# Will this change to a Trainium2 kernel pass its check?

The kernel runs 3 model parts in a row (sana, mpt1b, qwenmoe) on the 8 cores of one Trainium2 chip. It is written with Tile and Bass and kept as a source tree under src/, which a build step joins into one file. The check builds it, runs it in the instruction-level simulator with the race detector on, and compares the outputs with a reference. The source before the change passes.

## The change

~~~diff
--- a/src/common/project.py
+++ b/src/common/project.py
@@ -1,4 +1,3 @@
-from src.common.ticks import wait
 def project(pe, out, lhs, rhs, rows, more=(), meanwhile=(), soon=()):
     n = len(rows)
     for k, r in enumerate(rows):
@@ -18,11 +17,4 @@
     for j, (a, b) in enumerate(more):
         last = pe.matmul(out[0:32], a, b, start=False, stop=j == len(more) - 1)
     return last
-def warm_up(e, c, n):
-    pe = e.nc.tensor
-    bank = e.acc.take(pe)
-    wait(pe, (e.dve, c.made))
-    for _ in range(n):
-        last = pe.matmul(bank.f32[:, 0:128], c.ident[:], c.ones[:], start=True, stop=True)
-    bank.free = ((e.pe, e.pe.mark(last)),)
 
--- a/src/sana/order.py
+++ b/src/sana/order.py
@@ -1,4 +1,3 @@
-from src.common.project import warm_up
 from src.mpt1b import columns, prepare as mprep
 from src.sana import down, inputs, mix, oproj, prepare, qkv, state, up
 ORDER = (1, 2, 3, 0)
@@ -8,14 +7,13 @@
     head = lambda n, t, *calls: A.__setitem__((n, t), qkv.head_columns(e, c, p, n, t, T[t], calls))
     normed = lambda t: N.__setitem__(t, inputs.normed(e, c, p, t))
     ready = lambda t: T.__setitem__(t, inputs.turned(e, c, p, k.gains, t, N[t]))
-    warm_up(e, c, 64)
     normed(0), k.gains.turn(e, c), normed(1)
     ready(0), ready(1), normed(2), head("k", 0), head("k", 1)
-    k.more.turn(e, c)
-    G = prepare.make_G(e, p, k.more)
     ready(2), normed(3), head("k", 2), head("v", 0), head("v", 1, lambda: ready(3))
     mprep.load_up(e, m, k.ins, 0, 8, [(e.dve, N[3])])
     head("v", 2), head("k", 3), head("v", 3)
+    k.more.turn(e, c)
+    G = prepare.make_G(e, p, k.more)
     here = {}
     divided = lambda t: N.__setitem__(t, state.divided(e, p, t, [A["q", t], ksum]))
     turned = lambda t: qT.__setitem__(t, state.queries(e, c, p, t, N[t]))
--- a/src/schedule.py
+++ b/src/schedule.py
@@ -29,8 +29,9 @@
         self.m, self.q = MptPlan(e, self.shelf, p.mine), QwenPlan(e)
         self.q.ident16 = self.c.ident[0:16, 0:16]
         prepare.first_loads(e, p, ins, self.gains)
+        prepare.late_loads(e, p, ins)
+        e.stream.wait(e.nc.gpsimd, "s_v")
         self.more.load(e, p.more_rows, p.more_ends, "pool")
-        prepare.late_loads(e, p, ins)
         here = Slices(e.nc, e.nc.gpsimd)
         mprep.small_loads(e, self.m, ins, here)
         prepare.small_loads(e, p, ins, here)
~~~

## Review

The diff moves the load of more behind late_loads and a new wait for s_v in src/schedule.py, and drops warm_up. From that hunk: which order of loads stands in lines 29 to 38 of src/schedule.py?

~~~text
$ cat -n src/schedule.py | sed -n '1,75p'
1	from contextlib import ExitStack
2	from src.common.arena import Shelf
3	from src.common.consts import Consts
4	from src.common.env import Env
5	from src.common.gains import Gains
6	from src.common.outputs import Home, Spread
7	from src.mpt1b import down, order as mpt1b, prepare as mprep, up
8	from src.mpt1b.plan import Plan as MptPlan
9	from src.qwenmoe import oproj, order as qwenmoe, prepare as qprep, tokens
10	from src.qwenmoe.plan import Plan as QwenPlan
11	from src.sana import order as sana, prepare
12	from src.sana.loads import Slices
13	from src.sana.plan import Plan as SanaPlan
14	FIRST = ("sana_g_a", "sana_b_a")
15	MORE = ("sana_g_m", "sana_b_m", "mpt1b_g_a", "mpt1b_g_m", "qwenmoe_g_a")
16	class Stack:
17	    ROOTS = "natural_log_exp_and_others"
18	    def __init__(self, tc, es, ins):
19	        self.ins, self.e = ins, Env(tc, es)
20	        self.shelf = Shelf(self.e.arena, "S")
21	        self.y0, self.y2 = Home(self.e, "y0", [128, 4 * 280]), Spread(self.e, "y2")
22	        self.y1 = [Spread(self.e, f"y1_{i}") for i in range(2)]
23	    def start(self):
24	        e, ins = self.e, self.ins
25	        e.nc.scalar.preload_act_table_set(self.ROOTS)
26	        self.c = Consts(e, self.shelf)
27	        self.gains, self.more = (Gains(e, self.shelf, n, [(v, ins[v]) for v in vs], l) for n, vs, l in (("gains", FIRST, 0), ("more_gains", MORE, 6)))
28	        p = self.p = SanaPlan(e, self.shelf)
29	        self.m, self.q = MptPlan(e, self.shelf, p.mine), QwenPlan(e)
30	        self.q.ident16 = self.c.ident[0:16, 0:16]
31	        prepare.first_loads(e, p, ins, self.gains)
32	        self.more.load(e, p.more_rows, p.more_ends, "pool")
33	        prepare.late_loads(e, p, ins)
34	        here = Slices(e.nc, e.nc.gpsimd)
35	        mprep.small_loads(e, self.m, ins, here)
36	        prepare.small_loads(e, p, ins, here)
37	        mprep.load_attention(e, self.m, ins)
38	        prepare.clear(e, p)
39	        mprep.start(e, self.m)
40	    def first(self):
41	        self.x2 = mpt1b.attention(self, sana.tail(self, sana.attention(self)))
42	    def second(self):
43	        y = mpt1b.mlp_tiles(self, *self.x2)
44	        self.tokens = tokens.handed_over(self.e, self.c, self.q, self.m.y1, y)
45	        mpt1b.home(self, 0, y)
46	        self.y0.finish()
47	    def third(self):
48	        e, c, m, q = self.e, self.c, self.m, self.q
49	        qprep.load_values(e, q, self.ins, [])
50	        qprep.load_out(e, q, self.ins, [])
51	        e.nc.scalar.preload_act_table_set(self.ROOTS)
52	        s, h = qwenmoe.Steps(self, self.tokens), up.turned(e, c, m, 1, self.H[1])
53	        here = down.parts(e, m, 1, h, [[], [s.project], [], [s.query, s.score]])
54	        h = up.turned(e, c, m, 2, self.H[2])
55	        self.part = down.parts(e, m, 2, h, [[s.soften], [s.weigh], [s.mix, lambda: mpt1b.last(self, 1, here)], []])
56	        self.y2.send(q.y2_all[:], q.y2[:], [oproj.output(e, c, q, s.here)])
57	        self.y1[0].finish()
58	        self.y2.finish()
59	    def fourth(self):
60	        mpt1b.last(self, 2, self.part)
61	        self.y1[1].finish()
62	        self.e.exchange.finish()
63	def store_y0(tc, k, out):
64	    y0, q = out[:, :].rearrange("(t p) d -> p t d", p=128), tc.nc.sync
65	    with tc.If(q.partition_id() == 0):
66	        for r in range(8):
67	            part = k.y0.buf[r - 1, :, :].rearrange("p (t n) -> p t n", t=4) if r else k.p.y0[:]
68	            q.dma_start(out=y0[:, :, 256 * r:256 * r + 256], in_=part[:, :, 0:256])
69	            q.dma_start(out=y0[:, :, 2048 + 24 * r:2072 + 24 * r], in_=part[:, :, 256:280])
70	def section(tc, k, name, body):
71	    nc, done, end, loads = tc.nc, {}, tc.alloc_semaphore(f"end_{name}"), tc.alloc_semaphore(f"loads_{name}")
72	    with tc.tile_critical(name=name, done=done):
73	        block = nc.cur_bb.bb
74	        first = len(block.instructions)
75	        body()
~~~

Lines 31 to 36 of src/schedule.py showed first_loads, then more.load with "pool", then late_loads, then Slices on gpsimd. From these names, what do first_loads, late_loads, make_G and small_loads in src/sana/prepare.py issue, on which queues, and into which tiles?

~~~text
$ cat -n src/sana/prepare.py | sed -n '1,75p'
1	from src.common.consts import ALU
2	from src.common.ticks import wait
3	from src.sana.loads import Slices, columns, matrix, mix_order, part, row
4	def first_loads(e, p, I, gains):
5	    nc, put = e.nc, e.stream.put
6	    cuts = e.cuts = Slices(nc, nc.sync)
7	    xs = I["sana_x"][:, :].rearrange("(t p) d -> p t d", p=128)
8	    mat = lambda m: put(f"s_{m}", matrix(p.w[m], I[f"sana_w_{m}"], cuts.heads)
9	                        + [(p.w[m][96:97, 16, :], I[f"sana_b_{m}"][cuts.heads].unsqueeze(0))], piece=1024)
10	    tile = lambda t: put(f"x{t}", [(p.x[:, t, :], xs[:, t, :])], piece=8192)
11	    tile(0), gains.load(e, p.gain_rows, p.gain_ends, "sp"), tile(1), mat("k"), tile(2), mat("v"), tile(3), mat("q")
12	def late_loads(e, p, I):
13	    zero = e.dve.mark(e.nc.vector.memset(p.w["o"][0:64, 14, :], 0.0))
14	    p.zero = e.dve, zero
15	    e.stream.put("s_o", mix_order(p.w["o"], I["sana_w_o"], e.cuts, 0)[0], [p.zero])
16	    for m in ("mup", "mdown"):
17	        e.stream.put(f"s_{m}", part(p.w[m], I[f"sana_w_{m}"], e.cuts, 0))
18	def small_loads(e, p, I, here):
19	    put = lambda name, pairs, after=(): e.stream.put(name, pairs, after, queue="pool")
20	    put("s_b_out", [x for i, m in enumerate(("o", "mup")) for x in row(p.b_out[:, i, :], I[f"sana_b_{m}"], here)])
21	    put("s_xo", columns(p.xo, I["sana_x"], here) + row(p.gm[:], I["sana_g_m"], here))
22	    (_, wide), (main, narrow) = (mix_order(p.w["o"], I["sana_w_o"], here, i) for i in range(2))
23	    put("s_o_rest", main + wide + narrow, [p.zero])
24	    put("s_mup_rest", part(p.w["mup"], I["sana_w_mup"], here, 1))
25	    bias = [(p.w["mdown"][96:97, 16, at:at + n], I["sana_b_mdown"][cols].unsqueeze(0)) for cols, at, n in here.parts]
26	    put("s_mdown_rest", part(p.w["mdown"], I["sana_w_mdown"], here, 1) + bias)
27	def make_G(e, p, gains):
28	    g, pool = e.nc.gpsimd, e.pool
29	    g.memset(p.own[:], 1.0)
30	    m = pool.mark(g.memset(p.G[:], 0.0))
31	    wait(g, (pool, m))
32	    zero = (pool, m)
33	    m = pool.mark(g.affine_select(out=p.own[:], in_=p.own[:], compare_op=ALU.is_ge, fill=0.0, base=0, pattern=[[-12, 8]], channel_multiplier=1))
34	    wait(g, (pool, m))
35	    m = pool.mark(g.affine_select(out=p.own[:], in_=p.own[:], compare_op=ALU.is_ge, fill=0.0, base=11, pattern=[[12, 8]], channel_multiplier=-1))
36	    wait(g, (pool, m))
37	    blank = pool.mark(g.memset(p.pick[:], 0.0))
38	    m = gains.spread(e, p.G, "sana_g_m", g, pool, zero)
39	    for k in (16, 17):
40	        g.tensor_scalar(out=p.G[0:96, k, 0:8], in0=p.own[0:96, :], scalar1=gains.column("sana_g_m", k, 96), scalar2=None, op0=ALU.mult)
41	    i, j = gains.col["sana_b_m"], gains.tail["sana_b_m"]
42	    g.tensor_copy(p.G[:, 0:16, 8], gains.b[:, i:i + 16])
43	    g.tensor_copy(p.G[0:96, 16:18, 8], gains.b[0:96, j:j + 2])
44	    wait(g, (pool, blank))
45	    m = pool.mark(g.memset(p.pick[:, 8:9], 1.0))
46	    return pool, m
47	def clear(e, p):
48	    v, none = e.nc.vector, (e.dve, 0)
49	    for md in p.md:
50	        v.memset(md[:], 0.0)
51	    for t in range(4):
52	        v.memset(p.xt[4 + t][96:97, 16, :], 1.0)
53	    p.one = {}
54	    p.xn_free, p.xc_free, p.hid_free = ([none] * 2 for _ in range(3))
~~~

src/sana/prepare.py lines 4 to 26 showed which stream names go to which queue and that late_loads and small_loads pass through e.stream.put. From that call and the new e.stream.wait in the diff: how are counts and semaphores kept in src/common/stream.py, and what does wait need of "s_v"?

~~~text
$ cat -n src/common/stream.py | sed -n '1,60p'
1	from src.common.ticks import wait
2	DEPTH = 8
3	class Queue:
4	    def __init__(self, tc, engine, name, depth=DEPTH):
5	        self.engine, self.turn = engine, 0
6	        self.ring = [[tc.alloc_semaphore(f"{name}{i}"), 0] for i in range(depth)]
7	    def next(self):
8	        slot = self.ring[self.turn % len(self.ring)]
9	        self.turn += 1
10	        if slot[1]:
11	            self.engine.wait_ge(*slot)
12	        return slot
13	class Stream:
14	    def __init__(self, tc):
15	        nc = tc.nc
16	        self.queues = {"sp": Queue(tc, nc.sync, "load"), "pool": Queue(tc, nc.gpsimd, "small", 4)}
17	        self.landed = {}
18	    def put(self, name, pairs, after=(), queue="sp", piece=512):
19	        q = self.queues[queue]
20	        slot = q.next()
21	        wait(q.engine, *after)
22	        for out, in_ in pairs:
23	            q.engine.dma_start(out=out, in_=in_, max_dma_last_dim=piece).then_inc(slot[0], 16)
24	            slot[1] += 16
25	        self.landed[name] = tuple(slot)
26	    def wait(self, engine, *names):
27	        for name in names:
28	            engine.wait_ge(*self.landed[name])
~~~

src/common/stream.py lines 26 to 28 showed that wait takes the ring semaphore and count that the put for "s_v" recorded, and lines 7 to 12 that the ring of 8 is reused after a wait on its own count. Now, from more.load, k.more.turn and make_G in the diff: what do load and turn of Gains issue and wait for?

~~~text
$ cat -n src/common/gains.py | sed -n '1,60p'
1	from src.common.consts import BF, F32, P
2	from src.common.ticks import wait
3	class Gains:
4	    def __init__(self, e, shelf, name, vectors, last):
5	        self.name, self.vectors = name, vectors
6	        n = self.n = 16 * len(vectors)
7	        long = self.long = [name for name, x in vectors if x.shape[0] > 2048]
8	        self.col = {name: 16 * i for i, (name, _) in enumerate(vectors)}
9	        self.tail = {name: n + 2 * i for i, name in enumerate(long)}
10	        cols = n + 2 * len(long)
11	        self.f, self.b = shelf.put(f"{name}_f", [P, cols], F32, 0, last), shelf.put(f"{name}_b", [P, cols], BF, 0, 3)
12	    def load(self, e, rows, ends, queue):
13	        self.rows, self.ends = rows, ends
14	        e.stream.put(self.name, [(rows[self.col[m]:self.col[m] + 16, :], x[0:2048].rearrange("(k p) -> k p", p=P)) for m, x in self.vectors]
15	                     + [(ends[:, i, :], dict(self.vectors)[m][2048:2240].unsqueeze(0)) for i, m in enumerate(self.long)], queue=queue)
16	    def turn(self, e, c):
17	        pe, v, n, long, rows, ends = e.nc.tensor, e.nc.vector, self.n, self.long, self.rows, self.ends
18	        e.stream.wait(pe, self.name)
19	        wait(pe, (e.dve, c.made))
20	        main, rest = e.turns.take(pe), e.side.take(pe)
21	        pe.transpose(main.bf16[:, 0:n], rows[:], c.ident[0:n, 0:n])
22	        for i in range(len(long)):
23	            for j in range(2):
24	                at = 2 * i + j
25	                last = pe.matmul(rest.f32[0:96, at:at + 1], ends[:, i, :].rearrange("o (p j) -> o p j", j=2)[:, :, j], c.ones[0:1, 0:1], start=True, stop=True)
26	        wait(v, (e.pe, e.pe.mark(last)))
27	        for out in (self.b, self.f):
28	            v.tensor_copy(out[:, 0:n], main.bf16[:, 0:n])
29	            self.made = e.dve.mark(v.tensor_copy(out[0:96, n:n + 2 * len(long)], rest.f32[0:96, 0:2 * len(long)]))
30	        main.free = rest.free = ((e.dve, self.made),)
31	    def column(self, name, k, rows=P):
32	        i = self.col[name] + k if k < 16 else self.tail[name] + k - 16
33	        return self.f[0:rows, i:i + 1]
34	    def spread(self, e, G, name, engine, tick, start):
35	        wait(engine, start, (e.dve, self.made))
36	        flat = G[:].rearrange("p k c -> p (k c)")[:, 0:520].rearrange("p (r x) -> p r x", x=65)
37	        i = self.col[name]
38	        src = self.b[:, i:i + 16].rearrange("p (r j) -> p r j", j=2)
39	        for j in range(2):
40	            m = tick.mark(engine.tensor_copy(flat[:, :, 32 * j], src[:, :, j]))
41	        return m
~~~

src/common/gains.py lines 16 to 30 showed that turn has pe read rows and ends after a stream wait, and takes e.turns and e.side. Lines 32 of src/schedule.py and 11 of src/sana/prepare.py name p.more_rows, p.more_ends and p.gain_rows. Following the SanaPlan import, where does src/sana/plan.py place them, and who lies on the same bytes?

~~~text
$ cat -n src/sana/plan.py | sed -n '1,75p'
1	from src.common.arena import Shelf
2	from src.common.consts import BF, F32, P
3	from src.sana.config import COLS, D, HEADS, KT, N_HEADS, TILES
4	class Plan:
5	    def __init__(self, e, small):
6	        a = e.arena
7	        self.w = {m: a.place(f"sw_{m}", "D", at, [P, KT, HEADS], BF, 0, 0) for m, at in (("q", 0), ("v", 10368), ("k", 47616))}
8	        self.x = a.place("sx", "D", 20736, [P, TILES, D], BF, 0, 0)
9	        self.xn = [a.place(f"sxn{i}", "D", 38656 + 4480 * i, [P, D], BF, 0, 0) for i in range(2)]
10	        self.w |= {m: a.place(f"sw_{m}", "W", 10080 * i, [P, KT, COLS], BF, 0, 2) for i, m in enumerate(("o", "mup", "mdown"))}
11	        self.xt = [a.place(f"xt{i}", "XT", 4608 * i, [P, KT, P], BF, 0, 2) for i in range(8)]
12	        s = Shelf(a, "E")
13	        self.b_out = s.put("sb_out", [1, 2, COLS], BF, 0, 2)
14	        self.xo = s.put("sxo", [P, TILES, COLS], BF, 0, 2)
15	        self.gm = s.put("sgm", [P, COLS], BF, 0, 2)
16	        self.rest = [s.put(f"srest{i}", [16, 2, P], BF, 1, 2) for i in range(4)]
17	        self.G = s.put("sG", [P, KT, 32], BF, 0, 2)
18	        self.own = s.put("sown", [P, 8], F32, 0, 2)
19	        self.pick = s.put("spick", [1, 32], BF, 0, 2)
20	        self.gw = s.put("sgw", [P, COLS], BF, 0, 2)
21	        self.stat = [s.put(f"sstat{i}", [P, 8], F32, 0, 2) for i in range(4)]
22	        self.tmp = [s.put(f"stmp{i}", [P, 8], F32, 0, 2) for i in range(4)]
23	        self.stats = [s.put(f"sstats{i}", [P, 8, 8], F32, 0, 2) for i in range(4)]
24	        self.md = [s.put(f"smd{i}", [P, P], BF, 0, 2) for i in range(4)]
25	        t = Shelf(a, "E", s.offset)
26	        self.kN, self.vN, self.qd = (t.put(f"s{m}N", [P, TILES, HEADS], BF, 0, 1) for m in ("k", "v", "qd"))
27	        self.qN = t.put("sqN", [P, TILES, HEADS], F32, 0, 1)
28	        self.qT = t.put("sqT", [P, TILES, 3, P], BF, 0, 1)
29	        self.bd = t.put("sbd", [P, 3, P], BF, 1, 1)
30	        self.ksum, self.prod = (t.put(f"s{m}", [P, HEADS], F32, 1, 1) for m in ("ksum", "prod"))
31	        self.den = t.put("sden", [P, TILES, N_HEADS], F32, 1, 1)
32	        self.gain_rows, self.gain_ends = t.put("sgain_rows", [32, P], BF, 0, 0), t.put("sgain_ends", [1, 2, 192], BF, 0, 0)
33	        self.more_rows, self.more_ends = t.put("smore_rows", [80, P], BF, 0, 0), t.put("smore_ends", [1, 2, 192], BF, 0, 0)
34	        self.bn = [t.put(f"sbn{i}", [P, 5, 6], F32, 0, 0) for i in range(2)]
35	        t = Shelf(a, "E", s.offset)
36	        self.x2 = t.put("sx2", [P, TILES, COLS], F32, 2, 2)
37	        self.xc = [t.put(f"sxc{i}", [P, COLS], BF, 2, 2) for i in range(2)]
38	        self.hid = [t.put(f"shid{i}", [P, COLS], BF, 2, 2) for i in range(2)]
39	        self.rows = [t.put(f"srows{i}", [P, P], BF, 2, 2) for i in range(4)]
40	        self.mine = [small.put(f"mine{i}", [P, 2, P], BF, 1, 3 if i else 4) for i in range(4)]
41	        self.y0 = small.put("y0", [P, TILES, COLS], BF, 2, 4)
~~~

src/sana/plan.py lines 32 to 33 give gain_rows, gain_ends, more_rows and more_ends separate places on one shelf in phase 0, so the later turn shares no bytes there in that phase. From the second hunk, which calls in src/sana/order.py stand between the old and the new place of turn and make_G, and who uses G?

~~~text
$ cat -n src/sana/order.py | sed -n '1,70p'
1	from src.common.project import warm_up
2	from src.mpt1b import columns, prepare as mprep
3	from src.sana import down, inputs, mix, oproj, prepare, qkv, state, up
4	ORDER = (1, 2, 3, 0)
5	def attention(k):
6	    e, c, p, m = k.e, k.c, k.p, k.m
7	    T, A, qT, N = {}, {}, {}, {}
8	    head = lambda n, t, *calls: A.__setitem__((n, t), qkv.head_columns(e, c, p, n, t, T[t], calls))
9	    normed = lambda t: N.__setitem__(t, inputs.normed(e, c, p, t))
10	    ready = lambda t: T.__setitem__(t, inputs.turned(e, c, p, k.gains, t, N[t]))
11	    warm_up(e, c, 64)
12	    normed(0), k.gains.turn(e, c), normed(1)
13	    ready(0), ready(1), normed(2), head("k", 0), head("k", 1)
14	    k.more.turn(e, c)
15	    G = prepare.make_G(e, p, k.more)
16	    ready(2), normed(3), head("k", 2), head("v", 0), head("v", 1, lambda: ready(3))
17	    mprep.load_up(e, m, k.ins, 0, 8, [(e.dve, N[3])])
18	    head("v", 2), head("k", 3), head("v", 3)
19	    here = {}
20	    divided = lambda t: N.__setitem__(t, state.divided(e, p, t, [A["q", t], ksum]))
21	    turned = lambda t: qT.__setitem__(t, state.queries(e, c, p, t, N[t]))
22	    mixed = lambda t: here.__setitem__(t, mix.mixed(e, p, t, [bd, qT[t]]))
23	    a, b, c4, d = ORDER
24	    head("q", a)
25	    bd, ksum = state.states(e, c, p, [A["k", 3], A["v", 3]])
26	    divided(a)
27	    head("q", b, lambda: turned(a))
28	    divided(b)
29	    head("q", c4, lambda: mixed(a), lambda: turned(b))
30	    divided(c4)
31	    head("q", d, lambda: mixed(b), lambda: turned(c4))
32	    divided(d)
33	    k.phase0 = [e.pe.at()]
34	    e.stream.wait(e.nc.tensor, "s_b_out")
35	    mixed(c4)
36	    k.gw = up.fold_up(e, p, [G])
37	    turned(d)
38	    mixed(d)
39	    return here
40	def tail(k, here):
41	    e, c, p, m = k.e, k.c, k.p, k.m
42	    e.stream.wait(e.nc.vector, "s_xo", "m_own")
43	    C, x2, M, H, hid, x = {}, {}, {}, {}, {}, {}
44	    send = lambda t: x2.__setitem__(t, oproj.send_residual(e, c, p, t, C[t]))
45	    for t, before in zip(ORDER, (None, *ORDER)):
46	        C[t] = oproj.residual(e, c, p, t, here[t], [] if before is None else [lambda: send(before)])
47	    send(ORDER[-1])
48	    k.alibi = mprep.alibi(e, m, k.phase0)
49	    M = {t: up.merged(e, c, p, t, x2[t]) for t in ORDER[:2]}
50	    sent = lambda t: hid.__setitem__(t, up.send_hidden(e, c, p, t, H[t]))
51	    for t, before in zip(ORDER, (None, *ORDER)):
52	        H[t] = up.hidden(e, c, p, t, x2[t], k.gw, M[t], [] if before is None else [lambda: sent(before)])
53	        if t == ORDER[1]:
54	            e.nc.scalar.preload_act_table_set(k.ROOTS)
55	            M |= {t: up.merged(e, c, p, t, x2[t]) for t in ORDER[2:]}
56	    Ga = mprep.make_G(e, m, k.more, "mpt1b_g_a", [])
57	    gone = lambda t: x.__setitem__(t, columns.send(e, c, m, t, m.xT[t], C[t]))
58	    for i, (t, before) in enumerate(zip(ORDER, (None, *ORDER))):
59	        y = down.output(e, c, p, t, hid[t], [lambda: sent(ORDER[-1])] if before is None else [lambda: gone(before - 1)])
60	        mprep.load_up(e, m, k.ins, 8 + 2 * i, 10 + 2 * i, [e.pe.at()])
61	        if t:
62	            C[t - 1] = columns.centred(e, m, t - 1, p.y0[:, t, 0:256], y)
63	    e.nc.scalar.preload_act_table_set(k.ROOTS)
64	    k.free_sana = [e.pe.at(), e.act.at(), e.dve.at(), *(s.at() for s in e.exchange.sent)]
65	    k.gw_qkv = mprep.fold(e, m, "qkv", [Ga])
66	    return x
~~~

Lines 16 to 18 of src/sana/order.py lie between the places; fold_up takes G at line 36. Hazards open: bank rotation in acc, turns and side; a wait lost with warm_up or the move; counts on the load rings; the new gpsimd wait blocking. From turn's takes, where are banks made, taken and freed, and who names c.made?

~~~text
$ grep -rnE 'class Banks|def take|Banks\(|(acc|turns|side)\.take|\.free = |warm_up|c\.made|self\.made =' src
src/mpt1b/down.py:13:        bank = e.acc.take(pe)
src/mpt1b/down.py:20:        bank.free = ((tick, k),)
src/mpt1b/down.py:29:    bank = e.acc.take(pe)
src/mpt1b/down.py:35:    bank.free = ((e.dve, k),)
src/mpt1b/mix.py:4:    bank = e.acc.take(pe)
src/mpt1b/mix.py:15:    bank.free = ((e.act, k),)
src/mpt1b/columns.py:15:    bank.free = ((e.act, k),)
src/mpt1b/up.py:14:        bank = e.acc.take(pe)
src/mpt1b/up.py:22:        bank.free = ((e.act, k),)
src/mpt1b/up.py:31:    bank.free = ((e.dve, k),)
src/mpt1b/scores.py:9:    bank = e.side.take(nc.tensor)
src/mpt1b/scores.py:15:    bank.free = ((e.dve, k),)
src/mpt1b/scores.py:25:    bank.free = ((tick, k),)
src/mpt1b/prepare.py:58:        bank = e.side.take(nc.tensor)
src/mpt1b/prepare.py:63:        bank.free = ((e.dve, k),)
src/mpt1b/qkv.py:10:    bank = e.acc.take(pe)
src/mpt1b/qkv.py:18:    bank.free = ((e.act, k),)
src/mpt1b/qkv.py:22:    bank = e.acc.take(pe)
src/mpt1b/qkv.py:27:    bank.free = ((e.dve, k),)
src/mpt1b/qkv.py:36:    bank.free = ((e.dve, k),)
src/mpt1b/oproj.py:9:    bank = e.acc.take(nc.tensor)
src/mpt1b/oproj.py:14:    bank.free = ((e.dve, k),)
src/qwenmoe/tokens.py:11:    bank.free = ((e.dve, k),)
src/qwenmoe/tokens.py:21:    bank = e.side.take(nc.tensor)
src/qwenmoe/tokens.py:28:    bank.free = ((e.act, a),)
src/qwenmoe/tokens.py:36:    qk, val = e.acc.take(pe), e.acc.take(pe)
src/qwenmoe/tokens.py:44:    qk.free, val.free = ((e.dve, a),), ((e.dve, b),)
src/qwenmoe/mix.py:6:    bank = e.side.take(pe)
src/qwenmoe/mix.py:18:    bank.free = ((e.dve, k),)
src/qwenmoe/rope.py:29:    bank.free = ((e.dve, a),)
src/qwenmoe/soften.py:23:    bank.free = ((e.dve, k),)
src/qwenmoe/scores.py:7:    bank = e.side.take(pe)
src/qwenmoe/scores.py:15:    bank.free = ((e.dve, k),)
src/qwenmoe/scores.py:19:    bank = e.side.take(pe)
src/qwenmoe/scores.py:27:    bank.free = ((e.dve, k),)
src/qwenmoe/prepare.py:25:    bank = e.turns.take(pe)
src/qwenmoe/prepare.py:31:    bank.free = ((tick, k),)
src/qwenmoe/oproj.py:8:    bank = e.acc.take(pe)
src/qwenmoe/oproj.py:16:    bank.free = ((e.dve, k),)
src/sana/down.py:9:    bank = e.acc.take(nc.tensor)
(76 lines in all)
~~~

The grep stopped at 40 of 76 lines and showed neither where banks are made nor c.made; that stays open. A further hazard from lines 14 to 17 of src/sana/order.py: load_up waits for N[3], which stood after turn and now stands before it. In src/mpt1b/prepare.py, what does load_up write, on which queue, and what do small_loads and load_attention issue?

~~~text
$ cat -n src/mpt1b/prepare.py | sed -n '1,70p'
1	from src.common.consts import ALU, P
2	from src.common.project import column_sums
3	from src.common.ticks import wait
4	from src.mpt1b.config import COLS, HIDDEN, HIDE, ROWS, SCALE, T
5	def rows_of(dst, w):
6	    return (dst, w[:, :].rearrange("(k p) n -> p k n", p=P))
7	def small_loads(e, m, I, cuts):
8	    here = cuts.parts[0][0]
9	    e.stream.put("m_own", [(m.own[:, i, :], I[f"mpt1b_{g}"][here].unsqueeze(0).to_broadcast((P, COLS))) for i, g in enumerate(("g_a", "g_m"))]
10	                 + [(m.slope_bf[:], I["mpt1b_slope"][:].unsqueeze(0).to_broadcast((P, 2)))], queue="pool")
11	def load_attention(e, m, I):
12	    for i, n in enumerate("qkv"):
13	        e.stream.put(f"m_{n}", [rows_of(m.w_qkv[:, :, COLS * i:COLS * i + COLS], I[f"mpt1b_w_{n}"])])
14	def load_out(e, m, I, after):
15	    e.stream.put("m_o", [rows_of(m.w_o[:], I["mpt1b_w_o"])], after)
16	def load_up(e, m, I, first, last, after):
17	    m.up_loads.append(f"m_up{first}")
18	    e.stream.put(m.up_loads[-1], [(m.w_up[:, i, :], I["mpt1b_w_up"][P * i:P * i + P, :]) for i in range(first, last)], after)
19	def load_down(e, m, I, k, after):
20	    m.down_loads.append(f"m_down{k}")
21	    e.stream.put(m.down_loads[-1], [(m.w_down[:, k, :], I["mpt1b_w_down"][P * k:P * k + P, :])], after)
22	def start(e, m):
23	    v, none = e.nc.vector, (e.dve, 0)
24	    for md in m.md:
25	        k = e.dve.mark(v.memset(md[:], 0.0))
26	    m.md_free, m.up_loads, m.down_loads = [(e.dve, k)] * 3, [], []
27	    m.xc_free, m.qkN_free, m.hid_free, m.hidT_free, m.part_free = ([none] * 2 for _ in range(5))
28	    m.p_free, m.pT_free = [none] * 2, [none] * 2
29	def alibi(e, m, ready):
30	    g, v = e.nc.gpsimd, e.nc.vector
31	    wait(g, *ready)
32	    a = e.pool.mark(g.iota(m.gap[:], pattern=[[1, T]], base=-256, channel_multiplier=-1, allow_small_or_imprecise_dtypes=True))
33	    b = e.pool.mark(g.memset(m.hide[:], 0.0))
34	    wait(g, (e.pool, b))
35	    b = e.pool.mark(g.affine_select(out=m.hide[:], in_=m.hide[:], compare_op=ALU.is_ge, fill=HIDE, base=0, pattern=[[-1, P]], channel_multiplier=1))
36	    e.stream.wait(v, "m_own")
37	    wait(v, (e.pool, b), *ready)
38	    k = e.dve.mark(v.tensor_scalar(out=m.slope[:, 2:4], in0=m.slope_bf[:], scalar1=1.0 / SCALE, scalar2=None, op0=ALU.mult))
39	    wait(v, (e.dve, k))
40	    for h in range(2):
41	        k = e.dve.mark(v.tensor_scalar(out=m.bias[:, h, :], in0=m.gap[:], scalar1=m.slope[:, 2 + h:3 + h], scalar2=None, op0=ALU.mult))
42	    wait(v, (e.dve, k))
43	    for h in range(2):
44	        k = e.dve.mark(v.tensor_tensor(out=m.bias[:, h, 256:T], in0=m.bias[:, h, 256:T], in1=m.hide[:], op=ALU.add))
45	    return e.dve, k
46	def make_G(e, m, gains, name, free):
47	    g, pool = e.nc.gpsimd, e.pool
48	    wait(g, *free)
49	    zero = pool.mark(g.memset(m.G[:], 0.0))
50	    return pool, gains.spread(e, m.G, name, g, pool, (pool, zero))
51	def fold(e, m, which, ready):
52	    nc = e.nc
53	    w, gw, n, names = (m.w_qkv, m.gw_qkv, 3 * COLS, ("m_q", "m_k", "m_v")) if which == "qkv" else (m.w_up, m.gw_up, HIDDEN, m.up_loads)
54	    e.stream.wait(nc.tensor, *names)
55	    wait(nc.tensor, *ready)
56	    for lo in range(0, n, 512):
57	        hi = min(n, lo + 512)
58	        bank = e.side.take(nc.tensor)
59	        out = bank.f32[:, 0:hi - lo]
60	        last = e.pe.mark(column_sums(nc.tensor, out, m.G, lambda k: w[:, k, lo:hi], ROWS))
61	        wait(nc.vector, (e.pe, last))
62	        k = e.dve.mark(nc.vector.tensor_copy(gw[:, lo:hi], out))
63	        bank.free = ((e.dve, k),)
64	    m.G_read = e.pe, last
65	    return e.dve, k
~~~

src/mpt1b/prepare.py lines 16 to 18 show load_up writing m.w_up[:, first:last] on the stream's default queue once N[3] is reached, and lines 11 to 13 show load_attention passing no marks of its own to wait for. From these and the "E" shelf of src/sana/plan.py: which tiles does src/mpt1b/plan.py place, in which region, offset and phases?

~~~text
$ grep -rnE 'place\(|put\(|Shelf\(|for i, m in|offset' src/mpt1b/plan.py
8:        self.w_qkv = a.place("mw_qkv", "M", 0, [P, KT, 3 * COLS], BF, 0, 3)
9:        self.w_o = a.place("mw_o", "M", 24576, [P, KT, COLS], BF, 0, 3)
10:        self.w_up = a.place("mw_up", "D", 20736, [P, KT, HIDDEN], BF, 1, 5)
11:        self.w_down = a.place("mw_down", "E", 0, [P, HT, D], BF, 3, 6)
12:        self.xT = [a.place(f"mxT{t}", "XT", 4608 * (5 + t), [P, KT, P], BF, 3, 3) for t in range(TILES)]
13:        self.x2T = [a.place(f"mx2T{t}", "XT", 4608 * (5 + t), [P, KT, P], BF, 4, 4 + t // 2) for t in range(TILES)]
14:        self.mixT = [a.place(f"mmixT{t}", "XT", 4608 * (1 + t), [P, KT, P], BF, 3, 3 + t // 2) for t in range(TILES)]
15:        self.got = [a.place(f"mgot{t}", "XT", 4608 * (1 + t), [P, 8, COLS], BF, 4 + t // 2, 5 + t) for t in range(TILES)]
16:        self.y1_all = [a.place(f"y1_all{t}", "XT", 4608 * i, [P, 8, COLS], BF, 5 + t, 6 + t // 2) for t, i in enumerate((5, 1, 7))]
17:        self.part = [a.place(f"mpart{i}", "XT", 4608 * 4 * i, [P, D], BF, 4, 6) for i in range(2)]
18:        s, end = Shelf(a, "D", 8192), Shelf(a, "D", 53504)
19:        self.qkN = [s.put(f"mqkN{i}", [P, 2 * COLS], BF, 3, 3) for i in range(2)]
20:        self.vN = s.put("mvN", [P, TILES, COLS], BF, 3, 3)
21:        self.qkT = s.put("mqkT", [P, 4, T], BF, 3, 3)
22:        self.s = [s.put(f"ms{h}", [P, T], F32, 3, 3) for h in range(2)]
23:        self.p = [s.put(f"mp{h}", [P, T], BF, 3, 3) for h in range(2)]
24:        self.bias = end.put("mbias", [P, 2, T], F32, 1, 3)
25:        self.pT = [x.put(f"mpT{h}", [P, T], BF, 3, 3) for h, x in enumerate((s, end))]
26:        self.gap, self.hide = (a.place(f"m{n}", "D", 8192 + at, [P, w], F32, 1, 1) for n, at, w in (("gap", 0, T), ("hide", 1536, P)))
27:        s = Shelf(a, "D", 8192)
28:        self.hid = [s.put(f"mhid{i}", [P, HIDDEN], BF, 4, 6) for i in range(2)]
29:        self.hidT = [s.put(f"mhidT{i}", [P, HT, P], BF, 4, 6) for i in range(2)]
31:        self.x2 = s.put("mx2", [P, TILES, COLS], F32, 3, 7)
32:        self.y1 = s.put("my1", [P, TILES, COLS], BF, 5, 7)
33:        self.xc = [s.put(f"mxc{i}", [P, COLS], BF, 2, 3 + i) for i in range(2)]
34:        self.own = s.put("mown", [P, 2, COLS], BF, 0, 4)
35:        self.slope_bf = s.put("mslope_bf", [P, 2], BF, 0, 2)
36:        self.slope = s.put("mslope", [P, 4], F32, 0, 2)
37:        self.stat = [s.put(f"mstat{i}", [P, 8], F32, 2, 3 + i // 5) for i in range(2 * TILES)]
38:        self.stats = [s.put(f"mstats{i}", [P, 8, 8], F32, 2, LAST[i]) for i in range(2 * TILES)]
39:        self.tmp = [s.put(f"mtmp{i}", [P, 8], F32, 2, LAST[i]) for i in range(2 * TILES)]
40:        self.red = [s.put(f"mred{h}", [P, 8], F32, 3, 3) for h in range(2)]
41:        self.md = [s.put(f"mmd{i}", [P, P], BF, 0, 4 + i // 2) for i in range(TILES)]
42:        self.rows = [s.put(f"mrows{i}", [P, P], BF, 2, LAST[i]) for i in range(2 * TILES)]
43:        self.G = s.put("mG", [P, 17, 32], BF, 0, 3)
44:        s = Shelf(a, "W", 24576)
45:        self.gw_qkv = s.put("mgw_qkv", [P, 3 * COLS], BF, 3, 3)
46:        self.gw_up = s.put("mgw_up", [P, HIDDEN], BF, 3, 5)
~~~

src/mpt1b/plan.py line 10 puts mw_up at D 20736, the offset of sx, and line 11 puts mw_down on E in phases 3 to 6; the gain rows lie on E, so load_up's N[3] wait guards no byte of theirs. Open from the earlier grep: in src/common/banks.py, how does take wait, and what happens when a bank is untaken or unfreed?

~~~text
$ cat -n src/common/banks.py | sed -n '1,60p'
1	from src.common.consts import BF, F32
2	from src.common.ticks import wait
3	class Bank:
4	    def __init__(self, nc, es, i):
5	        self.t = es.enter_context(nc.psum_tensor(f"bank{i}", [128, 512], F32))
6	        self.free = ()
7	    @property
8	    def f32(self):
9	        return self.t[:]
10	    @property
11	    def bf16(self):
12	        return self.t[:].bitcast(BF)
13	class Ring:
14	    def __init__(self, banks):
15	        self.banks, self.i = list(banks), 0
16	    def take(self, pe):
17	        bank = self.banks[self.i % len(self.banks)]
18	        self.i += 1
19	        wait(pe, *bank.free)
20	        return bank
~~~

src/common/banks.py lines 16 to 20 show take waiting only for the bank's last recorded free, with no check that the former taker has freed it. From that and from p.own, p.pick and p.G in make_G: in src/sana, where are banks taken and freed, and which lines use those three tiles, the pool tick or c.made?

~~~text
$ grep -rnE '\.take\(|\.free = |\.free, |p\.(own|pick|G)\b|e\.pool|c\.made|gains\.|def (head_columns|turned|normed)' src/sana
src/sana/down.py:9:    bank = e.acc.take(nc.tensor)
src/sana/down.py:14:    bank.free = ((e.dve, m),)
src/sana/mix.py:7:    bank = e.side.take(pe)
src/sana/mix.py:15:    bank.free = ((e.act, m),)
src/sana/inputs.py:5:def normed(e, c, p, t):
src/sana/inputs.py:18:def turned(e, c, p, gains, t, ready):
src/sana/inputs.py:22:        bank = e.wide.take(pe)
src/sana/inputs.py:28:        wait(eng, (e.pe, m), (e.dve, gains.made))
src/sana/inputs.py:32:            g, b = gains.column("sana_g_a", k, r), gains.column("sana_b_a", k, r)
src/sana/inputs.py:37:        bank.free = ((tick, tick.mark(last)),)
src/sana/order.py:12:    normed(0), k.gains.turn(e, c), normed(1)
src/sana/state.py:7:    bank, total = e.side.take(pe), e.side.take(pe)
src/sana/state.py:14:    total.free = ((e.act, a),)
src/sana/state.py:20:    wait(v, (e.pe, e.pe.mark(last)), (e.dve, c.made))
src/sana/state.py:24:    bank.free = ((e.dve, m),)
src/sana/state.py:43:    bank.free = ((e.dve, m),)
src/sana/columns.py:11:    bank.free = ((tick, m),)
src/sana/up.py:12:    bank = e.side.take(nc.tensor)
src/sana/up.py:14:    last = column_sums(nc.tensor, out, p.G, lambda k: p.w["mup"][:, k, :], ROWS, [(p.pick[:], p.b_out[:, 1, :])])
src/sana/up.py:17:    bank.free = ((e.dve, m),)
src/sana/up.py:25:    bank = e.acc.take(nc.tensor)
src/sana/up.py:34:    bank.free = ((e.act, m),)
src/sana/prepare.py:11:    tile(0), gains.load(e, p.gain_rows, p.gain_ends, "sp"), tile(1), mat("k"), tile(2), mat("v"), tile(3), mat("q")
src/sana/prepare.py:28:    g, pool = e.nc.gpsimd, e.pool
src/sana/prepare.py:29:    g.memset(p.own[:], 1.0)
src/sana/prepare.py:30:    m = pool.mark(g.memset(p.G[:], 0.0))
src/sana/prepare.py:33:    m = pool.mark(g.affine_select(out=p.own[:], in_=p.own[:], compare_op=ALU.is_ge, fill=0.0, base=0, pattern=[[-12, 8]], channel_multiplier=1))
src/sana/prepare.py:35:    m = pool.mark(g.affine_select(out=p.own[:], in_=p.own[:], compare_op=ALU.is_ge, fill=0.0, base=11, pattern=[[12, 8]], channel_multiplier=-1))
src/sana/prepare.py:37:    blank = pool.mark(g.memset(p.pick[:], 0.0))
src/sana/prepare.py:38:    m = gains.spread(e, p.G, "sana_g_m", g, pool, zero)
src/sana/prepare.py:40:        g.tensor_scalar(out=p.G[0:96, k, 0:8], in0=p.own[0:96, :], scalar1=gains.column("sana_g_m", k, 96), scalar2=None, op0=ALU.mult)
src/sana/prepare.py:41:    i, j = gains.col["sana_b_m"], gains.tail["sana_b_m"]
src/sana/prepare.py:42:    g.tensor_copy(p.G[:, 0:16, 8], gains.b[:, i:i + 16])
src/sana/prepare.py:43:    g.tensor_copy(p.G[0:96, 16:18, 8], gains.b[0:96, j:j + 2])
src/sana/prepare.py:45:    m = pool.mark(g.memset(p.pick[:, 8:9], 1.0))
src/sana/qkv.py:5:def head_columns(e, c, p, m, t, ready, meanwhile=()):
src/sana/qkv.py:10:    bank = e.acc.take(nc.tensor)
src/sana/qkv.py:20:    bank.free = (mark,)
src/sana/oproj.py:12:    bank = e.acc.take(nc.tensor)
src/sana/oproj.py:19:    bank.free = ((e.dve, m),)
~~~

That grep showed head_columns taking e.acc at src/sana/qkv.py:10, inputs.turned taking e.wide at line 22, and p.G and p.pick used outside prepare.py at src/sana/up.py:14; p.own was not seen elsewhere in src/sana. Dropping warm_up shifts acc. From e.wide and e.acc: does src/common show rings sharing banks, and who sets made or waits on gpsimd?

~~~text
$ grep -rnE 'Ring\(|Bank\(|banks|self\.(acc|side|turns|wide)|def wait|def mark|wait_ge|gpsimd|self\.made|meanwhile|soon' src/common
src/common/outputs.py:15:        g = self.e.nc.gpsimd
src/common/outputs.py:28:        g = self.e.nc.gpsimd
src/common/outputs.py:36:        g = self.e.nc.gpsimd
src/common/outputs.py:43:        g = self.e.nc.gpsimd
src/common/arena.py:16:        self.nc, self.placed, self.made = nc, [], []
src/common/arena.py:30:        self.made.append(self.nc.alloc_sbuf_tensor_at(name, list(shape), dtype, offset=self.base + lo))
src/common/arena.py:31:        return self.made[-1]
src/common/gains.py:29:            self.made = e.dve.mark(v.tensor_copy(out[0:96, n:n + 2 * len(long)], rest.f32[0:96, 0:2 * len(long)]))
src/common/gains.py:30:        main.free = rest.free = ((e.dve, self.made),)
src/common/gains.py:35:        wait(engine, start, (e.dve, self.made))
src/common/banks.py:14:    def __init__(self, banks):
src/common/banks.py:15:        self.banks, self.i = list(banks), 0
src/common/banks.py:17:        bank = self.banks[self.i % len(self.banks)]
src/common/stream.py:11:            self.engine.wait_ge(*slot)
src/common/stream.py:16:        self.queues = {"sp": Queue(tc, nc.sync, "load"), "pool": Queue(tc, nc.gpsimd, "small", 4)}
src/common/stream.py:26:    def wait(self, engine, *names):
src/common/stream.py:28:            engine.wait_ge(*self.landed[name])
src/common/project.py:2:def project(pe, out, lhs, rhs, rows, more=(), meanwhile=(), soon=()):
src/common/project.py:5:        for call in {n - 12: soon, n - 6: meanwhile}.get(k, ()):
src/common/consts.py:14:        zero = pool.mark(nc.gpsimd.memset(self.identf[:], 0.0))
src/common/consts.py:15:        wait(nc.gpsimd, (pool, zero))
src/common/consts.py:16:        self.ready = pool.mark(nc.gpsimd.affine_select(
src/common/consts.py:23:        self.made = dve.mark(nc.vector.tensor_copy(self.ident[:], self.identf[:]))
src/common/consts.py:24:        wait(nc.vector, (dve, self.made))
src/common/consts.py:27:            self.made = dve.mark(nc.vector.memset(self.blocks[s, s], 1.0))
src/common/env.py:2:from src.common.banks import Bank, Ring
src/common/env.py:11:        banks = self.banks = [Bank(self.nc, es, i) for i in range(8)]
src/common/env.py:12:        self.acc = Ring(banks[0:4])
src/common/env.py:13:        self.turns = Ring(banks[4:6])
src/common/env.py:14:        self.side = Ring(banks[6:8])
src/common/env.py:15:        self.wide = Ring(banks[4:8])
src/common/env.py:20:        return [t[:] for t in (*self.arena.made, *(b.t for b in self.banks), *self.others) if t.name in names]
src/common/exchange.py:4:        self.tc, self.g = tc, tc.nc.gpsimd
src/common/ticks.py:4:    def mark(self, inst, by=1):
src/common/ticks.py:10:def wait(engine, *marks):
src/common/ticks.py:13:            engine.wait_ge(tick.sem, n)
~~~

The last lines answer the ring question: src/common/env.py:12 to 15 give acc banks 0 to 3, and wide shares banks 4 to 7 with turns and side; project.py lists no gpsimd wait. Consts sets made on the vector engine. Left unread: head_columns's whole body and section after line 75. Does the check agree that the moved turn, the lost warm-up and the new wait are harmless?

## Verdict

1. The change drops warm_up, moves more.turn and make_G behind head("v", 3), and puts late_loads and a gpsimd wait for s_v before more.load.
2. Blocking: first_loads puts s_v on sp before that wait (prepare.py:11). Its ring slot is the sixth of 8, and the eight first puts wait for no earlier slot (stream.py:7-12). s_v needs nothing from gpsimd, so no cycle follows.
3. Count: m_v is put 14 on sp and reuses that slot, but sp first waits for the s_v count, so later increments cannot stand in for it.
4. late_loads: its memset and more.load share no tile; s_o and s_o_rest still wait for p.zero.
5. Banks: acc is banks 0-3, disjoint from wide, turns and side (env.py:12-15). Without warm_up acc only rotates by one. wide shares banks 4-7 with turn, but free lies on the shared Bank, and turned sets it at inputs.py:37 and turn at gains.py:30, each before the moved turn or its followers take.
6. c.made: turn itself waits for it (gains.py:19), before ready(0).
7. Memory: more_rows has its own phase-0 place on E (plan.py:33); load_up writes D 20736, so N[3] guarded none of it.
8. G: fold_up is handed G; up.py:14 reads p.G and p.pick; spread waits for made (gains.py:35).
9. Open: the rest of section and the body of head_columns were not read; both likely harmless. Turn sharing banks weighs most, and comes out ordered.

Forecast: passes.

## The check

~~~text
tile_stack_sana_mpt1b_qwenmoe.py: 49 modules, 1530 lines
Relative error of output 0 in the simulator: 2.710e-03
Relative error of output 1 in the simulator: 4.012e-03
Relative error of output 2 in the simulator: 4.808e-03
1 passed
~~~

## What the pass rests on

The changed kernel passed, with relative errors of 2.710e-03, 4.012e-03 and 4.808e-03, so the forecast of passes held. The change starts the load of more later, after s_v, and the stream wait at src/common/gains.py:18 ties its arrival to turn. If that wait alone is dropped for more_gains, while gains keeps its own, does the later place of turn order anything by itself?

Line 18 of src/common/gains.py makes the tensor engine wait until the load of more_rows and more_ends has landed. The change holds that load back behind s_v on gpsimd and sets turn behind head("v", 3); the tensor engine's own progress past s_v says nothing of a load that starts only after s_v. Without the wait for more_gains, the transpose at line 21 and the matmuls at line 25 read rows and ends with nothing ordering them after the DMA writes. The race detector should report a RaceCondition; if the bytes have not yet arrived, an uninitialized read is possible instead.

~~~diff
--- a/src/common/gains.py
+++ b/src/common/gains.py
@@ -15,7 +15,8 @@
                      + [(ends[:, i, :], dict(self.vectors)[m][2048:2240].unsqueeze(0)) for i, m in enumerate(self.long)], queue=queue)
     def turn(self, e, c):
         pe, v, n, long, rows, ends = e.nc.tensor, e.nc.vector, self.n, self.long, self.rows, self.ends
-        e.stream.wait(pe, self.name)
+        if self.name == "gains":
+            e.stream.wait(pe, self.name)
         wait(pe, (e.dve, c.made))
         main, rest = e.turns.take(pe), e.side.take(pe)
         pe.transpose(main.bf16[:, 0:n], rows[:], c.ident[0:n, 0:n])
~~~

It should fail in the simulator with a RaceCondition between the load into smore_rows or smore_ends and the tensor engine's read in turn, likely first at line 21 of src/common/gains.py.

~~~text
tile_stack_sana_mpt1b_qwenmoe.py: 49 modules, 1531 lines
E   concourse.bass_interp.WorkerRaceCondition: Worker process crashed during simulation: 1 (exit code 1), 2 (exit code 1), 3 (exit code 1), 4 (exit code 1), 5 (exit code 1), 6 (exit code 1), 7 (exit code 1), 8 (exit code 1)
E   Worker 1 raised bass_rust.RaceCondition: Single-core race (core 0)
E   READ(timed_kernel/smore_rows_177) without proper synchronization with prior op WRITE(timed_kernel/smore_rows_177) that updates small0 to 16, but this READ only waited on small0 >= 0. The prior op is SDMA packets on SWDGE queue 0 (qPoolDynamic) engines 0,1,2,3,4,5,6,7,8,9,10,11,12,13,14,15 (#0 on engine 0).
E   Prior Instruction I-339 :  PL DMACopy wait:S[load5]>=64 out=[dt.bfloat16@timed_kernel/smore_rows_177_set:[[128, 16], [1, 128]]] in=[dt.bfloat16@sana_g_m_set:[[128, 16], [1, 128]]] queue=qPoolDynamic mode=Copy oob_is_err=True cce_op=AluOpType.bypass single_packet=False ant_dge_precooked=False  update:S[small0]+=16 layer=timed_kernel
E   Current Instruction I-862 :  PE Matmult wait:S[t_dve]>=44 out=[dt.bfloat16@bank5_set:[[1024, 128], [1, 80]]] in=[dt.bfloat16@timed_kernel/ident_98_set:[[128, 80], [1, 80]], dt.bfloat16@timed_kernel/smore_rows_177_set:[[128, 80], [1, 128]]] start_tensor_calc=True stop_tensor_calc=True is_transpose=True tile_size=(128, 128) tile_position=(0, 0)  layer=timed_kernel
E   Prior WRITE AP: PhysicalAccessPattern(ap=[[128, 16], [1, 128]], offset=0, dtype=dt.bfloat16, dynamic_ap_info=None, memref='timed_kernel/smore_rows_177', memsetref='timed_kernel/smore_rows_177_set', shape_register=None, bass_ap=None)
E   Current READ AP: PhysicalAccessPattern(ap=[[128, 80], [1, 128]], offset=0, dtype=dt.bfloat16, dynamic_ap_info=None, memref='timed_kernel/smore_rows_177', memsetref='timed_kernel/smore_rows_177_set', shape_register=None, bass_ap=None)
E   Shadow view of prior WRITE:180
E   Shadow view of current READ:408
E   Prior Instruction Traceback:
E     File "test_sim_stack_sana_mpt1b_qwenmoe.py", line 1161, in test_tile_stack_sana_mpt1b_qwenmoe
E       _rtest()
E     File "test_sim_stack_sana_mpt1b_qwenmoe.py", line 867, in test_tile_stack_sana_mpt1b_qwenmoe
E       _ret = tile_stack_sana_mpt1b_qwenmoe_kernel(tc, ins, outs)
E     File "src/main.py:11, in tile_stack_sana_mpt1b_qwenmoe_kernel
E       schedule__run(tc, ins, outs)
E     File "src/schedule.py:90, in schedule__run
E       k.start()
E     File "src/schedule.py:34, in start
E       self.more.load(e, p.more_rows, p.more_ends, "pool")
E     File "src/common/gains.py:14, in load
E       e.stream.put(self.name, [(rows[self.col[m]:self.col[m] + 16, :], x[0:2048].rearrange("(k p) -> k p", p=common_consts__P)) for m, x in self.vectors]
E     File "src/common/stream.py:23, in put
E       q.engine.dma_start(out=out, in_=in_, max_dma_last_dim=piece).then_inc(slot[0], 16)
E   Current Instruction Traceback:
E     File "test_sim_stack_sana_mpt1b_qwenmoe.py", line 1161, in test_tile_stack_sana_mpt1b_qwenmoe
E       _rtest()
E     File "test_sim_stack_sana_mpt1b_qwenmoe.py", line 867, in test_tile_stack_sana_mpt1b_qwenmoe
E       _ret = tile_stack_sana_mpt1b_qwenmoe_kernel(tc, ins, outs)
E     File "src/main.py:11, in tile_stack_sana_mpt1b_qwenmoe_kernel
E       schedule__run(tc, ins, outs)
E     File "src/schedule.py:91, in schedule__run
E       k.first()
E     File "src/schedule.py:42, in first
E       self.x2 = mpt1b_order__attention(self, sana_order__tail(self, sana_order__attention(self)))
E     File "src/sana/order.py:15, in sana_order__attention
E       k.more.turn(e, c)
E     File "src/common/gains.py:22, in turn
E       pe.transpose(main.bf16[:, 0:n], rows[:], c.ident[0:n, 0:n])
E   caused by RuntimeError: in instruction I-862: OpDebugInfo(OpDebugInfoData { op_name: None, tensorizer_id: None, filename: Some("tile_stack_sana_mpt1b_qwenmoe.py"), lineno: Some(204), bass_funcname: Some("common_gains__Gains.turn"), kernel_name: Some("test_tile_stack_sana_mpt1b_qwenmoe:timed_kernel"), 
E   (The other workers' errors are in this exception's `raised`, and on stderr.)
1 failed
~~~

## Why

The change starts more.load in src/schedule.py behind a gpsimd wait for s_v and moves k.more.turn behind head("v", 3) in src/sana/order.py. The stream wait at src/common/gains.py:18 lies inside turn, so it moves with the reads of smore_rows. The changed kernel passed; with that wait removed for more_gains alone, all 8 workers crashed, and worker 1 reported a RaceCondition: of small0 the transpose had waited for no more than >= 0, while a DMA of the load, itself held by load5 >= 64, updates small0 to 16. The runs do not isolate the bank order, the lost warm_up, the moved late_loads or make_G. To carry away: the kernel passed with turn at either place while turn waited for its own load, and the changed kernel failed once that wait was gone.

Read before the verdict: src/schedule.py:1-75, src/sana/prepare.py:1-75, src/common/stream.py:1-60, src/common/gains.py:1-60, src/sana/plan.py:1-75, src/sana/order.py:1-70, src/mpt1b/prepare.py:1-70, src/common/banks.py:1-60.
